# Will this change to a Trainium2 kernel pass its check?

The kernel runs 3 model parts in a row (vith, minicpm2, bitnet) on the 8 cores of one Trainium2 chip. It is written with Tile and Bass and kept as a source tree under src/, which a build step joins into one file. The check builds it, runs it in the instruction-level simulator with the race detector on, and compares the outputs with a reference. The source before the change passes.

## The change

~~~diff
--- a/src/schedule.py
+++ b/src/schedule.py
@@ -38,9 +38,9 @@
     weave(k, "v_oproj1", v_oproj.run(k, V1, banks=banks.HIGH), (warm(k, banks.SUM, 5, 1), 0, 2))
     v_oproj.share(k, V1)
     keys = [(lo, min(60, lo + 8), (0, 1, 3, 4)[i % 4], i % 2 == 0) for i, lo in enumerate(range(0, 60, 8))]
+    weave(k, "v_keys0", b_cache.turns(k, keys[:3]))
     weave(k, "v_norm0", v_norms.second(k, V0), (warm(k, 5, 3, 2), 0, 1))
     v_norms.share(k, V0)
-    weave(k, "v_keys0", b_cache.turns(k, keys[:3]))
     weave(k, "v_norm1", v_norms.second(k, V1), (b_cache.turns(k, keys[3:5]), 1, 1), (warm(k, 5, 3, 2), 0, 1), (m_mlp.clear(k), 3, 1), (m_attention.clear(k), 3, 1))
     v_norms.share(k, V1)
     weave(k, "v_keys1", b_cache.turns(k, keys[5:]), (warm(k, 5, 1, 2), 2, 1))
@@ -65,7 +65,7 @@
     qkv_b, attn = m_qkv.cut(k, B), m_attention.cut(k, (A, B), gap=2)
     weave(k, "m_warm", warm(k, 2, 1, 6))
     weave(k, "m_qkva", m_qkv.cut(k, A, m_qkv.WIDE).steps(), (m_norms.keep_input(k, A), 1, 1), (qkv_b.steps(1), 2, 1), (stream.beside(3), 3, 1))
-    weave(k, "m_attna", attn.steps(6), (qkv_b.steps(), 0, 1), (stream.beside(9, 2), 0, 1), (warm(k, 2, 6, 1), 0, 1))
+    weave(k, "m_attna", attn.steps(6), (qkv_b.steps(), 0, 1), (stream.beside(5, 2), 0, 1), (warm(k, 2, 6, 1), 0, 1))
     weave(k, "m_oproja", m_oproj.run(k, A), (attn.steps(1), 3, 1))
     m_oproj.share(k, A)
     weave(k, "m_firstc", _v1_to_m(k), (attn.steps(2), 0, 2), (m_norms.keep_input(k, B), 3, 1), (warm(k, 0, 4, 1), 0, 1))
@@ -73,18 +73,17 @@
     weave(k, "m_norm2a", m_norms.second(k, A), (attn.steps(2), 0, 1), (m_norms.keep_input(k, C), 2, 1), (warm(k, 0, 4, 1), 0, 1))
     m_norms.share(k, A)
     weave(k, "m_attnb", attn.steps(), (v_output.turn(k, V0, (2, 2)), 0, 1), (warm(k, 0, 3, 2), 0, 1))
-    weave(k, "m_gatea", m_mlp.gate_up(k, A, every=12).steps(), (stream.beside(4), 0, 1))
-    v_output.store(k, V0)
+    weave(k, "m_gatea", m_mlp.gate_up(k, A, every=12).steps(), (stream.beside(5), 0, 1))
     weave(k, "m_downa", m_mlp.down(k, A))
     m_oproj.share(k, A)
     weave(k, "m_oprojb", m_oproj.run(k, B, banks=banks.HIGH))
     m_oproj.share(k, B)
-    weave(k, "m_qkvc", m_qkv.cut(k, C).steps(), (v_output.turn(k, V1, (2, 2)), 0, 1))
+    weave(k, "m_qkvc", m_qkv.cut(k, C).steps(), (v_output.turn(k, V1, (2, 2)), 0, 1), (stream.beside(2), 1, 1))
     k.stage = "m_c"
     weave(k, "b_first", _a_to_bitnet(k), (warm(k, 0, 2, 2), 0, 1))
     b_norms.share(k)
     attn = m_attention.cut(k, (C,))
-    weave(k, "m_attnc0", attn.steps(5), (m_norms.second(k, B, bank=1), 0, 1), (m_output.turn(k, A, (2, 2)), 1, 1), (warm(k, 0, 4, 2), 0, 1))
+    weave(k, "m_attnc0", attn.steps(4), (m_norms.second(k, B, bank=1), 0, 1), (m_output.turn(k, A, (2, 2)), 1, 1), (warm(k, 0, 4, 1), 0, 1))
     m_norms.share(k, B)
     return attn
 def _a_to_bitnet(k):
@@ -92,34 +91,35 @@
     yield from b_norms.first(k, k.dve.count)
 def _bitnet(k, stream, attn):
     k.stage = "b_qkv"
-    weave(k, "b_qkv", b_qkv.run(k), (stream.beside(5, 2, "dve"), 0, 1), (b_norms.keep_input(k), 0, 1))
+    weave(k, "b_qkv", b_qkv.run(k), (attn.steps(1), 2, 1), (stream.beside(3, 2, "dve"), 0, 1), (b_norms.keep_input(k), 0, 1))
     b_qkv.share(k)
     b_norms.slices(k)
     weave(k, "m_attnc1", attn.steps(), (warm(k, 0, 2, 2), 0, 1))
     m_output.store(k, A)
-    v_output.store(k, V1)
-    weave(k, "m_oprojc", m_oproj.run(k, C, banks=banks.WIDE), (stream.beside(3), 6, 1))
+    weave(k, "m_oprojc", m_oproj.run(k, C, banks=banks.WIDE), (stream.beside(3), 0, 2))
     m_oproj.share(k, C)
     k.stage = "b_attn"
     weave(k, "b_rope", b_rope.run(k), (warm(k, 3, 2, 2), 0, 1), (stream.beside(3), 0, 1))
     gate_b = m_mlp.gate_up(k, B, every=8)
-    weave(k, "b_scores", b_scores.run(k, banks.B_KEYS, banks.B_ROWS, banks.B_BACK), (gate_b.steps(6), 0, 1), (stream.beside(4, 2), 0, 1))
+    weave(k, "b_scores", b_scores.run(k, banks.B_KEYS, banks.B_ROWS, banks.B_BACK), (gate_b.steps(6), 0, 1), (stream.beside(3), 0, 1))
     weave(k, "b_mix", b_mix.run(k))
     b_mix.share(k)
     k.stage = "b_oproj"
     weave(k, "m_gateb", gate_b.steps())
     weave(k, "m_norm2c", m_norms.second(k, C), (warm(k, 0, 2, 2), 0, 1))
     m_norms.share(k, C)
-    weave(k, "b_oproj", b_oproj.run(k), (stream.beside(2, 2, "dve"), 0, 1))
+    weave(k, "b_oproj", b_oproj.run(k), (stream.beside(3, 2, "dve"), 0, 1))
     b_oproj.share(k)
     weave(k, "m_downb", m_mlp.down(k, B, banks=banks.WIDE))
     m_oproj.share(k, B)
     weave(k, "b_norm2", b_norms.second(k), (warm(k, 5, 2, 2), 0, 1))
     b_norms.share(k)
+    v_output.store(k, V0)
+    v_output.store(k, V1)
     gate_c = m_mlp.gate_up(k, C, every=12, tables=False)
-    weave(k, "m_gatec0", gate_c.steps(5))
+    weave(k, "m_gatec0", gate_c.steps(5), (stream.beside(2), 3, 1))
     k.stage = "b_mlp"
-    weave(k, "b_gate", b_mlp.gate(k), (stream.beside(3, 2, "dve"), 0, 1))
+    weave(k, "b_gate", b_mlp.gate(k), (stream.beside(4, 2, "dve"), 0, 1))
     weave(k, "m_finb", m_output.finish(k, B))
     weave(k, "b_up", b_mlp.up(k), (m_output.turn(k, B, (2, 7)), 1, 1), (stream.beside(8, 2), 0, 1))
     b_mlp.share(k)
~~~

## Review

The change moves the weave v_keys0 ahead of v_norm0 in src/schedule.py, moves v_output.store for V0 and V1 later, and alters counts of stream.beside and attn.steps. Which file defines the stream?

~~~text
$ grep -rnE 'def beside|def now|def turns?\(|def store|def weave|class |def keep_input|def share' src
src/minicpm2/output.py:14:def turn(k, part, turn_banks, half=None):
src/minicpm2/output.py:18:def store(k, part):
src/minicpm2/output.py:23:def store_last(k, part, half):
src/minicpm2/tables.py:17:def turn(k, turn_banks):
src/minicpm2/mlp.py:59:def share_half(k, part, first):
src/minicpm2/norms.py:8:def share(k, part):
src/minicpm2/norms.py:14:def keep_input(k, part):
src/minicpm2/oproj.py:12:def share(k, part):
src/common/parts.py:2:class Part:
src/common/section.py:3:class Line:
src/common/section.py:13:class Lines:
src/common/section.py:33:def weave(k, name, main, *others):
src/common/arena.py:40:class Split:
src/common/arena.py:50:class Arena:
src/common/cut.py:3:class Cut:
src/common/stream.py:4:class Load:
src/common/stream.py:20:class Stream:
src/common/stream.py:40:    def now(self, count):
src/common/stream.py:44:    def beside(self, count, each=1, behind="pe"):
src/common/rows.py:2:def turn(k, out, y, banks, each=8):
src/common/vectors.py:29:def turn(k, bank):
src/common/attention.py:4:class Unit:
src/common/attention.py:7:class Mix:
src/common/attention.py:30:    def turn(u):
src/common/attention.py:41:    def store(u):
src/common/kernel.py:3:class Kernel:
src/vith/output.py:9:def turn(k, part, turn_banks):
src/vith/output.py:11:def store(k, part):
src/vith/embed.py:21:def turn(k):
src/vith/norms.py:5:def share(k, part):
src/vith/oproj.py:13:def share(k, part):
src/build.py:43:class Module:
src/build.py:112:            self.edit(n.lineno, line.index(n.name.encode(), line.index(b"class " if isinstance(n, ast.ClassDef) else b"def ", n.col_offset) + 4), n.name, self.prefix + n.name)
src/bitnet/down.py:17:def store(k):
src/bitnet/mix.py:23:def share(k):
src/bitnet/mlp.py:35:def share(k):
src/bitnet/cache.py:2:def turns(k, jobs):
src/bitnet/scores.py:5:class _Half:
src/bitnet/scores.py:23:    def turn(self):
src/bitnet/qkv.py:18:def share(k):
(43 lines in all)
~~~

The definition grep placed stream.beside at src/common/stream.py line 44. How does the stream issue its loads, on which queue, and what guards a load against readers of its destination?

~~~text
$ cat -n src/common/stream.py | sed -n '1,80p'
1	from src.common.arena import Split
2	from src.common.section import section
3	RING = 6
4	class Load:
5	    def __init__(self, name, src, stage, view=lambda t: t[:], cut=1, piece=0):
6	        self.name, self.src, self.stage, self.view, self.cut, self.piece = name, src, stage, view, cut, piece
7	    def pieces(self):
8	        return [(self, i) for i in range(self.cut)]
9	    def operands(self, k, i):
10	        buffer, src = k.sb[self.name], self.src(k)
11	        if isinstance(buffer, Split):
12	            dst = self.view(buffer.pieces[self.piece + i])
13	            return dst, src if self.cut == 1 else src[:, i * dst.shape[1] : (i + 1) * dst.shape[1]], (self.name, self.piece + i)
14	        dst = self.view(buffer)
15	        if self.cut == 1:
16	            return dst, src, self.name
17	        n = dst.shape[1]
18	        lo, hi = i * n // self.cut, (i + 1) * n // self.cut
19	        return dst[:, lo:hi], src[:, lo:hi], self.name
20	class Stream:
21	    def __init__(self, k, loads, stages):
22	        self.k, self.stages = k, stages
23	        self.queue = [piece for load in loads for piece in load.pieces()]
24	        self.issued, self.counts = 0, {}
25	        self.ring = [k.tc.alloc_semaphore(f"load{i}") for i in range(RING)]
26	    def _issue(self):
27	        k, (load, i) = self.k, self.queue.pop(0)
28	        assert self.stages.index(load.stage) <= self.stages.index(k.stage), f"{load.name} is not due in {k.stage}"
29	        if self.counts.get("section") is not k.done:
30	            self.counts = {"section": k.done}
31	        slot = self.issued % RING
32	        sem, before = self.ring[slot], self.counts.get(slot, 0)
33	        if before:
34	            k.nc.sync.wait_ge(sem, before)
35	        dst, src, thing = load.operands(k, i)
36	        k.nc.sync.dma_start(dst, src).then_inc(sem, 16)
37	        self.counts[slot] = before + 16
38	        k.done.setdefault((sem, before + 16), []).extend(t[:] for t in k.sb.tensors(thing))
39	        self.issued += 1
40	    def now(self, count):
41	        for _ in range(count):
42	            with section(self.k, f"load_{self.issued}"):
43	                self._issue()
44	    def beside(self, count, each=1, behind="pe"):
45	        k = self.k
46	        line = getattr(k, behind)
47	        while not line.count:
48	            yield
49	        while count > 0:
50	            k.nc.sync.wait_ge(line.sem, line.count)
51	            for _ in range(min(each, count)):
52	                self._issue()
53	            count -= each
54	            yield
~~~

src/common/stream.py lines 26 to 39 assert that a load is due no later than the current stage, and take the stream's six ring semaphores in turn, with counts that restart in each section; beside, at lines 44 to 54, waits on the count of the line named by behind. Where is the list of loads built, and where are k.done and the stage lists used?

~~~text
$ grep -rnE 'Load\(|Stream\(|k\.done|\.done\b|STAGES|k\.stage|Arena\(|RING' src
src/main.py:8:from src.schedule import STAGES, run
src/main.py:15:    arena = Arena(nc, consts.ENTRIES + vectors.ENTRIES + norm.ENTRIES + vith.ENTRIES + minicpm2.ENTRIES + bitnet.ENTRIES, vith.SPLITS | minicpm2.SPLITS | bitnet.SPLITS, STAGES)
src/main.py:20:        run(k, Stream(k, vith.LOADS + bitnet.KEYS + minicpm2.LOADS + bitnet.LOADS, STAGES))
src/minicpm2/plan.py:65:    Load("m_wqkv", _tiles("minicpm2_w_q", cols=slice(0, 128)), "v_qkv", _part(0, 128)),
src/minicpm2/plan.py:66:    Load("m_wqkv", _tiles("minicpm2_w_k"), "v_qkv", _part(128, 192)),
src/minicpm2/plan.py:67:    Load("m_wqkv", _tiles("minicpm2_w_q", cols=slice(128, 192)), "v_qkv", _part(192, 256)),
src/minicpm2/plan.py:68:    Load("m_wqkv", _tiles("minicpm2_w_v"), "v_qkv", _part(256, 320)),
src/minicpm2/plan.py:69:    Load("m_wo01", lambda k: k.ins["minicpm2_w_o"][0:128, :], "v_attn"),
src/minicpm2/plan.py:70:    Load("m_wo2", lambda k: k.ins["minicpm2_w_o"][128:192, :], "v_attn", lambda t: t[0:64, :]),
src/minicpm2/plan.py:71:    Load("m_wgate", _tiles("minicpm2_w_gate"), "v_attn", cut=4),
src/minicpm2/plan.py:72:    Load("m_wup", _tiles("minicpm2_w_up"), "v_attn", cut=4),
src/minicpm2/plan.py:73:    Load("m_wdown", lambda k: k.ins["minicpm2_w_down"][0:384, :].rearrange("(t p) m -> p t m", p=128), "v_attn", cut=3),
src/minicpm2/plan.py:74:    Load("m_wdown", lambda k: k.ins["minicpm2_w_down"][384:480, :], "v_attn", lambda t: t[32:128, 0, :], piece=3),
src/minicpm2/attention.py:43:    p, stat = [f"m_p{i}" for i in range(attention.RING)], [f"m_stat{i}" for i in range(attention.RING)]
src/schedule.py:8:STAGES = ["start", "v_qkv", "v_attn", "v_mlp", "m_ab", "m_c", "b_qkv", "b_attn", "b_oproj", "b_mlp", "tail", "end"]
src/schedule.py:29:    k.stage = "v_qkv"
src/schedule.py:32:    k.stage = "v_attn"
src/schedule.py:47:    k.stage = "v_mlp"
src/schedule.py:64:    k.stage = "m_ab"
src/schedule.py:83:    k.stage = "m_c"
src/schedule.py:94:    k.stage = "b_qkv"
src/schedule.py:103:    k.stage = "b_attn"
src/schedule.py:109:    k.stage = "b_oproj"
src/schedule.py:121:    k.stage = "b_mlp"
src/schedule.py:127:    k.stage = "tail"
src/schedule.py:141:    k.stage = "start"
src/common/section.py:27:    k.done = {}
src/common/section.py:28:    with k.tc.tile_critical(name=name, done=k.done):
src/common/section.py:32:                k.done.setdefault((line.sem, line.count), [])
src/common/stream.py:3:RING = 6
src/common/stream.py:25:        self.ring = [k.tc.alloc_semaphore(f"load{i}") for i in range(RING)]
src/common/stream.py:28:        assert self.stages.index(load.stage) <= self.stages.index(k.stage), f"{load.name} is not due in {k.stage}"
src/common/stream.py:29:        if self.counts.get("section") is not k.done:
src/common/stream.py:30:            self.counts = {"section": k.done}
src/common/stream.py:31:        slot = self.issued % RING
src/common/stream.py:38:        k.done.setdefault((sem, before + 16), []).extend(t[:] for t in k.sb.tensors(thing))
src/common/attention.py:3:RING = 3
src/common/attention.py:16:        return unit, sb[p[u % RING]][0 : unit.rows, :], sb[stat[u % RING]][0 : unit.rows, :]
src/common/attention.py:26:        cut.mark(("peak", u), "dve", dve.reduce_max(st[:, 0:1], ps, axis=X, negate=True), bank, stat[u % RING])
src/common/attention.py:27:        cut.wait(act, ("peak", u), ("turn", u - RING))
(61 lines in all)
~~~

The grep placed Arena in src/main.py line 15 and the load order vith.LOADS, bitnet.KEYS, minicpm2.LOADS, bitnet.LOADS at line 20, with the minicpm2 loads at src/minicpm2/plan.py lines 65 to 74. What are the loads and the placements of src/bitnet/plan.py, if that file exists?

~~~text
$ cat -n src/bitnet/plan.py | sed -n '1,80p'
1	from src.bitnet.config import COLS, DIM, HALF, HEADS, HID, HIDDEN, HID_TILES, KV, KV_COLS, MINE, OUT_COLS, PAIRS, PAST, Q_COLS, QKV, SEQS, TILES, WIDTH
2	from src.common.hw import BF16, CORES, F32, MESH
3	from src.common.stream import Load
4	SHARDS = {
5	    **{f"bitnet_w_{n}": (None, MESH) for n in ("q", "k", "v", "o", "gate", "up", "down")},
6	    "bitnet_k_past": (MESH, None, None, None),
7	    "bitnet_v_past": (MESH, None, None, None),
8	}
9	ENTRIES = [
10	    ("b_kraw", (128, PAIRS, DIM), BF16, "v_qkv", "v_mlp"),
11	    ("b_kt", (128, PAIRS, PAST), BF16, "v_attn", "b_attn"),
12	    ("b_v", (128, PAIRS, DIM), BF16, "m_ab", "b_attn"),
13	    ("b_wqkv", (128, TILES, QKV), BF16, "m_ab", "b_qkv"),
14	    ("b_wo", (128, TILES, OUT_COLS), BF16, "b_qkv", "b_oproj"),
15	    ("b_wgate", (128, TILES, HIDDEN), BF16, "b_attn", "tail"),
16	    ("b_wup", (128, TILES, HIDDEN), BF16, "b_oproj", "tail"),
17	    ("b_wdown", (HID, CORES * HID_TILES, OUT_COLS), BF16, "b_mlp", "end"),
18	    ("b_trig", (128, 2), BF16, "start", "v_qkv"),
19	    ("b_sgn", (128, 2), F32, "start", "v_qkv"),
20	    ("b_rot", (128, 128), BF16, "start", "b_attn"),
21	    ("b_x", (128, TILES, MINE), F32, "m_c", "tail"),
22	    ("b_h", (128, TILES, MINE), BF16, "m_c", "tail"),
23	    ("b_hall", (128, CORES, TILES * MINE), BF16, "m_ab", "tail"),
24	    ("b_ht", (128, TILES, SEQS), BF16, "b_qkv", "tail"),
25	    ("b_xtok", (MINE, WIDTH), BF16, "m_c", "b_attn"),
26	    ("b_xs", (SEQS, OUT_COLS), BF16, "m_ab", "tail"),
27	    ("b_x1s", (SEQS, OUT_COLS), F32, "b_oproj", "end"),
28	    ("b_qkv", (SEQS, QKV), BF16, "b_qkv", "b_attn"),
29	    ("b_mine", (MINE, CORES * QKV), BF16, "m_c", "b_mlp"),
30	    ("b_t", (128, QKV * CORES // DIM, MINE), BF16, "b_attn", "b_attn"),
31	    ("b_q", (128, HEADS, MINE), BF16, "b_attn", "b_attn"),
32	    ("b_k", (128, KV, MINE), F32, "b_attn", "b_attn"),
33	    ("b_prod", (128, COLS), F32, "b_attn", "b_attn"),
34	    ("b_st", (128, COLS), F32, "b_attn", "b_attn"),
35	    ("b_p", (HALF, 2, PAST + 2), BF16, "b_attn", "b_attn"),
36	    ("b_stat", (HALF, 8), F32, "b_attn", "b_attn"),
37	    ("b_pt", (128, COLS), BF16, "b_attn", "b_attn"),
38	    ("b_pn", (1, COLS), BF16, "b_attn", "b_attn"),
39	    ("b_mnew", (128, COLS), F32, "b_attn", "b_attn"),
40	    ("b_mix", (128, HEADS, MINE), BF16, "b_attn", "b_oproj"),
41	    ("b_y", (SEQS, OUT_COLS), BF16, "b_oproj", "b_oproj"),
42	    ("b_relu", (SEQS, HIDDEN), F32, "b_mlp", "tail"),
43	    ("b_hid", (SEQS, HIDDEN), BF16, "b_mlp", "tail"),
44	    ("b_hidt", (HID, HID_TILES * SEQS), BF16, "b_mlp", "end"),
45	    ("b_hidall", (HID, CORES, HID_TILES * SEQS), BF16, "b_mlp", "end"),
46	    ("b_out", (SEQS, OUT_COLS), BF16, "b_mlp", "end"),
47	    ("b_outall", (SEQS, CORES, OUT_COLS), BF16, "b_mlp", "end"),
48	]
49	SPLITS = {"b_kraw": 6, "b_v": 6, "b_wo": 5, "b_wgate": 5, "b_wup": 5, "b_wdown": 8}
50	def _tiles(name, p=128):
51	    return lambda k: k.ins[name][:, :].rearrange("(t p) m -> p t m", p=p)
52	def _part(lo, hi):
53	    return lambda t: t[:, :, lo:hi]
54	def _pairs(name):
55	    return lambda k: k.ins[name][:, :, :, :].rearrange("b h s e -> s (b h) e")
56	KV_END = Q_COLS + KV_COLS
57	KEYS = [Load("b_kraw", _pairs("bitnet_k_past"), "v_qkv", cut=6)]
58	LOADS = [
59	    Load("b_wqkv", _tiles("bitnet_w_q"), "m_ab", _part(0, Q_COLS), cut=5),
60	    Load("b_wqkv", _tiles("bitnet_w_k"), "m_ab", _part(Q_COLS, KV_END)),
61	    Load("b_wqkv", _tiles("bitnet_w_v"), "m_ab", _part(KV_END, QKV)),
62	    Load("b_v", _pairs("bitnet_v_past"), "m_ab", cut=6),
63	    Load("b_wo", _tiles("bitnet_w_o"), "b_qkv", cut=5),
64	    Load("b_wgate", _tiles("bitnet_w_gate"), "b_attn", cut=5),
65	    Load("b_wup", _tiles("bitnet_w_up"), "b_oproj", cut=5),
66	    Load("b_wdown", _tiles("bitnet_w_down", HID), "b_mlp", cut=8),
67	]
~~~

src/bitnet/plan.py lines 9 to 67 give each tensor listed there a first and a last stage and each load listed there a due stage. The moved store stage is now b_oproj instead of m_ab and b_qkv. Which tiles does v_output.turn write, which does v_output.store read, and what does v_output.to_dram read later?

~~~text
$ cat -n src/vith/output.py | sed -n '1,40p'
1	from src.common import banks, exchange, residual, rows
2	from src.common.parts import A, B, C, V0
3	from src.vith.config import WIDTH
4	def _rows(k, part):
5	    return k.sb[f"rows{part.name}"][:, 0:WIDTH]
6	def finish(k, part):
7	    n = part.name
8	    yield from residual.add(k, k.sb[f"v_x{n}"][:], k.sb[f"v_rs{n}"][:], banks.SUM, copy16=k.sb[f"v_y{n}"][:], keep=False)
9	def turn(k, part, turn_banks):
10	    yield from rows.turn(k, _rows(k, part), k.sb[f"v_y{part.name}"][:], turn_banks)
11	def store(k, part):
12	    exchange.rows_everywhere(k, k.dram["v_out"][:, :], _rows(k, part), (A, B) if part is V0 else (C,))
13	def to_dram(k):
14	    k.nc.sync.dma_start(k.outs[0][:, :], k.dram["v_out"][:, :], cond=k.is_rank0)
~~~

src/vith/output.py lines 4 to 14 show that turn writes and store reads the tile rows of the part, and that to_dram copies v_out to the output. Which interval do these rows tiles have, and who else uses them or exchange.rows_everywhere?

~~~text
$ grep -rnE 'rows\{|"rows|rows_everywhere|v_out|m_out"|_rows\(k|b_xs|b_mine' src
src/main.py:10:RECEIVERS = ("v_hall", "v_rs", "m_hall", "m_rs", "b_hall", "b_mine", "b_xs", "b_hidall", "b_outall", "m_rowsall")
src/main.py:17:    k.dram = {"v_out": nc.dram_tensor("v_out", [512, 1280], BF16, addr_space="Shared"), "m_out": nc.dram_tensor("m_out", [512, 1536], BF16, addr_space="Shared")}
src/minicpm2/output.py:4:def _rows(k, part):
src/minicpm2/output.py:5:    return k.sb[{"a": "m_rowsa", "b": "rows0", "c": "rows1"}[part.name]][0 : part.width, :]
src/minicpm2/output.py:6:def _half_rows(k, first):
src/minicpm2/output.py:7:    return (k.sb["rows1"] if first else k.sb["rows2"])[:, 0 : WIDTH // 2]
src/minicpm2/output.py:16:    out = _rows(k, part) if half is None else _half_rows(k, half)
src/minicpm2/output.py:19:    exchange.rows_everywhere(k, k.dram["m_out"][:, :], _rows(k, part), (part,))
src/minicpm2/output.py:22:    k.nc.sync.dma_start(k.outs[1][rows, :], k.dram["m_out"][rows, :], cond=k.is_rank0)
src/minicpm2/output.py:27:    exchange.gather(k, rows_all, _half_rows(k, half))
src/minicpm2/plan.py:34:    ("rows0", (32, WIDTH), BF16, "m_ab", "end"),
src/minicpm2/plan.py:35:    ("rows1", (32, WIDTH), BF16, "m_ab", "end"),
src/minicpm2/plan.py:36:    ("rows2", (32, WIDTH // 2), BF16, "tail", "end"),
src/schedule.py:7:from src.vith import attention as v_attention, embed, mlp as v_mlp, norms as v_norms, oproj as v_oproj, output as v_output, qkv as v_qkv
src/schedule.py:57:    yield from v_output.finish(k, V0)
src/schedule.py:61:    yield from v_output.finish(k, V1)
src/schedule.py:75:    weave(k, "m_attnb", attn.steps(), (v_output.turn(k, V0, (2, 2)), 0, 1), (warm(k, 0, 3, 2), 0, 1))
src/schedule.py:77:    v_output.store(k, V0)
src/schedule.py:82:    weave(k, "m_qkvc", m_qkv.cut(k, C).steps(), (v_output.turn(k, V1, (2, 2)), 0, 1))
src/schedule.py:100:    v_output.store(k, V1)
src/schedule.py:129:    v_output.to_dram(k)
src/common/exchange.py:18:def rows_everywhere(k, out, rows, parts):
src/vith/output.py:4:def _rows(k, part):
src/vith/output.py:5:    return k.sb[f"rows{part.name}"][:, 0:WIDTH]
src/vith/output.py:10:    yield from rows.turn(k, _rows(k, part), k.sb[f"v_y{part.name}"][:], turn_banks)
src/vith/output.py:12:    exchange.rows_everywhere(k, k.dram["v_out"][:, :], _rows(k, part), (A, B) if part is V0 else (C,))
src/vith/output.py:14:    k.nc.sync.dma_start(k.outs[0][:, :], k.dram["v_out"][:, :], cond=k.is_rank0)
src/bitnet/rope.py:11:        tr = nc.tensor.transpose(ps[:, s * MINE : (s + 1) * MINE], sb["b_mine"][:, s * DIM : (s + 1) * DIM], sb["ident"][0:MINE, 0:MINE])
src/bitnet/rope.py:24:        pe=[*B_ROPE, "b_mine", "ident", "b_rot", "b_t"],
src/bitnet/plan.py:26:    ("b_xs", (SEQS, OUT_COLS), BF16, "m_ab", "tail"),
src/bitnet/plan.py:29:    ("b_mine", (MINE, CORES * QKV), BF16, "m_c", "b_mlp"),
src/bitnet/qkv.py:19:    exchange.sequences_to_owner(k, k.sb["b_mine"][:], k.sb["b_qkv"][:], Q_COLS)
src/bitnet/norms.py:22:    exchange.columns_to_owner(k, k.sb["b_xs"][:], k.sb["b_xtok"][:])
src/bitnet/norms.py:27:        tr = nc.tensor.transpose(ps[:, t * MINE : (t + 1) * MINE], sb["b_mine"][:, t * 128 : (t + 1) * 128], sb["ident"][0:MINE, 0:MINE])
src/bitnet/norms.py:30:    k.finish(pe=[SUM, "b_mine", "ident"], dve=[SUM, "b_x"])
src/bitnet/oproj.py:16:    k.dve.mark(nc.vector.tensor_tensor(sb["b_x1s"][:], ps, sb["b_xs"][:], op=ALU.add))
src/bitnet/oproj.py:17:    k.finish(pe=[B_OPROJ, "b_ht", "b_wo"], dve=[B_OPROJ, "b_ht", "b_hall", "b_xs", "b_x1s"], act=[B_OPROJ, "b_ht", "b_hall", "b_y"])
src/bitnet/oproj.py:20:    exchange.rows_to_owner(k, k.sb["b_mine"][:, 0:WIDTH], k.sb["b_y"][:])
~~~

src/minicpm2/plan.py lines 34 and 35 keep rows0 and rows1 from m_ab to end, and m_output line 5 reuses rows0 for part B and rows1 for part C. How does exchange.rows_everywhere at src/common/exchange.py line 18 send rows, and with which waits or semaphores?

~~~text
$ cat -n src/common/exchange.py | sed -n '1,70p'
1	from contextlib import contextmanager
2	from src.common.hw import CORES, GROUP
3	SEMS = 48
4	@contextmanager
5	def opened(k, receivers):
6	    outs = [(k.sb[r] if isinstance(r, str) else r)[:] for r in receivers]
7	    with k.tc.collective(replica_groups=GROUP, shared_outs=outs, sems=SEMS) as k.cc:
8	        k.slots = iter(k.cc.sems)
9	        yield
10	def _move(k, out, calls, how):
11	    got = next(k.slots)
12	    n = sum(k.cc.remote_dma_broadcast_einops(dst, src, remote_sem=got, **{how: pattern}) for dst, src, pattern in calls)
13	    k.cc.wait_inc(got, n, acquire=[out])
14	def gather(k, out, mine):
15	    _move(k, out, [(out, mine, "R p f -> S p R f")], "repeat")
16	def swap(k, out, parts):
17	    _move(k, out, [(out, parts, "R p S f -> S p R f")], "rearrange")
18	def rows_everywhere(k, out, rows, parts):
19	    calls, at = [], 0
20	    for part in parts:
21	        calls.append((out[part.cols, :], rows[at : at + part.width, :], "R p f -> S (R p) f"))
22	        at += part.width
23	    _move(k, out, calls, "repeat")
24	def sequences_to_owner(k, mine, qkv, q_cols):
25	    q_end = CORES * q_cols
26	    q = mine[:, 0:q_end].rearrange("a (r f) -> a r f", r=CORES)
27	    kv = mine[:, q_end:].rearrange("a (c r f) -> a c r f", c=2, r=CORES)
28	    _move(k, mine, [
29	        (q, qkv[:, 0:q_cols], "R (S a) f -> S a R f"),
30	        (kv, qkv[:, q_cols:].rearrange("n (c f) -> n c f", c=2), "R (S a) c f -> S a c R f"),
31	    ], "rearrange")
32	def rows_to_owner(k, mine, cols):
33	    _move(k, mine, [(mine.rearrange("a (r f) -> a r f", r=CORES), cols, "R (S a) f -> S a R f")], "rearrange")
34	def columns_to_owner(k, mine, rows):
35	    _move(k, mine, [(mine, rows, "R a (S f) -> S (R a) f")], "rearrange")
~~~

rows_everywhere takes one slot of k.cc and a wait_inc. Hazards opened: bank sharing of attn.steps(1) with b_qkv, the later v_output stores, the stream order, and loads due late. How does src/common/cut.py handle steps across sections?

~~~text
$ cat -n src/common/cut.py | sed -n '1,80p'
1	from src.common.section import wait
2	_END = object()
3	class Cut:
4	    def __init__(self, k, body):
5	        self.k, self.marks, self.uses, self.flush = k, {}, {}, lambda: None
6	        self.body, self.over = body(self), False
7	    def mark(self, key, engine, inst, *used):
8	        line = getattr(self.k, engine)
9	        self.marks[key] = line, line.mark(inst)
10	        for thing in used:
11	            self.uses[engine, thing] = line.count
12	        return line.count
13	    def wait(self, engine, *keys):
14	        for key in keys:
15	            if key in self.marks:
16	                wait(engine, *self.marks[key])
17	    def count(self, key):
18	        return self.marks[key][1]
19	    def _leave(self):
20	        self.flush()
21	        for (engine, thing), count in self.uses.items():
22	            self.k.used(getattr(self.k, engine), count, thing)
23	        self.marks, self.uses = {}, {}
24	    def steps(self, n=None):
25	        while n is None or n > 0:
26	            if next(self.body, _END) is _END:
27	                self.over = True
28	                break
29	            n = None if n is None else n - 1
30	            yield
31	        self._leave()
~~~

src/common/cut.py lines 19 to 31 hand on the uses collected so far when a call of steps ends. src/bitnet/qkv.py was named by grep with share at line 18. Which banks, tiles, engines and waits does b_qkv.run use, now that one attention step is woven into it?

~~~text
$ cat -n src/bitnet/qkv.py | sed -n '1,40p'
1	from src.bitnet import product
2	from src.bitnet.config import Q_COLS, QKV, SEQS
3	from src.common import exchange
4	from src.common.banks import B_QKV
5	from src.common.section import wait
6	def run(k):
7	    nc, sb = k.nc, k.sb
8	    ready = product.spread(k, sb["b_ht"][:], sb["b_hall"][:])
9	    yield
10	    ps = k.bank(B_QKV, SEQS, QKV)
11	    v = yield from product.run(k, ps, sb["b_ht"], sb["b_wqkv"], ready)
12	    wait(nc.vector, k.pe, v)
13	    v = k.dve.mark(nc.vector.tensor_copy(sb["b_qkv"][:, 0:Q_COLS], ps[:, 0:Q_COLS]))
14	    wait(nc.scalar, k.dve, v)
15	    k.act.mark(nc.scalar.copy(sb["b_qkv"][:, Q_COLS:], ps[:, Q_COLS:]))
16	    k.finish(pe=[B_QKV, "b_ht", "b_wqkv"], dve=[B_QKV, "b_ht", "b_hall", "b_qkv"], act=[B_QKV, "b_ht", "b_hall", "b_qkv"])
17	    yield
18	def share(k):
19	    exchange.sequences_to_owner(k, k.sb["b_mine"][:], k.sb["b_qkv"][:], Q_COLS)
~~~

The schedule names banks.HIGH, WIDE, SUM and the B_ names without printing numbers. Which PSUM banks do they hold in src/common/banks.py?

~~~text
$ cat -n src/common/banks.py | sed -n '1,40p'
1	PRODUCTS = (0, 1)
2	WIDE = (0, 1, 3, 4)
3	HIGH = (3, 4, 5, 6)
4	SUM = 2
5	LN_STAT = 7
6	SCORES = (3, 4, 5)
7	TURNS = (6, 7)
8	B_QKV, B_OPROJ = 0, 7
9	B_ROPE = (0, 1)
10	B_KEYS, B_ROWS, B_BACK = (2, 3), (4, 5), (6, 7)
11	B_MIX = (7, 5)
12	B_GATE, B_UP, B_HID = 4, 5, 6
13	B_DOWN = 7
~~~

src/common/attention.py was named by grep with RING 3 at line 3. Which steps, marks and waits does the shared attention code add to the cut?

~~~text
$ cat -n src/common/attention.py | sed -n '1,70p'
1	from src.common import banks
2	from src.common.hw import ALU, FN, X
3	RING = 3
4	class Unit:
5	    def __init__(self, rows, keys, score, starts, store, reads, out):
6	        self.rows, self.keys, self.score, self.starts, self.store, self.reads, self.out = rows, keys, score, starts, store, reads, out
7	class Mix:
8	    def __init__(self, products, take, reads, out):
9	        self.products, self.take, self.reads, self.out = products, take, reads, out
10	def run(cut, units, p, stat, mixes, by_act):
11	    k = cut.k
12	    pe, dve, act, sb = k.nc.tensor, k.nc.vector, k.nc.scalar, k.sb
13	    n, pending = len(units), []
14	    def views(u):
15	        unit = units[u]
16	        return unit, sb[p[u % RING]][0 : unit.rows, :], sb[stat[u % RING]][0 : unit.rows, :]
17	    def score(u):
18	        bank = banks.SCORES[u % 3]
19	        cut.wait(pe, ("exp", u - 3))
20	        cut.mark(("score", u), "pe", units[u].score(k.bank(bank, units[u].rows, units[u].keys)), bank, *units[u].reads)
21	    def peak(u):
22	        unit, w, st = views(u)
23	        bank = banks.SCORES[u % 3]
24	        ps = k.bank(bank, unit.rows, unit.keys)
25	        cut.wait(dve, ("score", u))
26	        cut.mark(("peak", u), "dve", dve.reduce_max(st[:, 0:1], ps, axis=X, negate=True), bank, stat[u % RING])
27	        cut.wait(act, ("peak", u), ("turn", u - RING))
28	        exp = act.activation(w[:, 0 : unit.keys], ps, FN.Exp, bias=st[:, 0:1], accum_out=st[:, 1:2])
29	        cut.mark(("exp", u), "act", exp, bank, p[u % RING], stat[u % RING])
30	    def turn(u):
31	        unit, w, st = views(u)
32	        cut.wait(dve, ("exp", u))
33	        cut.mark(("sum", u), "dve", dve.reciprocal(st[:, 2:3], st[:, 1:2]), stat[u % RING])
34	        cut.wait(dve, ("sum", u))
35	        cut.mark(("norm", u), "dve", dve.tensor_scalar(w[:, 0 : unit.keys], w[:, 0 : unit.keys], st[:, 2:3], None, op0=ALU.mult), stat[u % RING], p[u % RING])
36	        cut.wait(pe, ("free", u % 2), ("norm", u))
37	        ps = k.bank16(banks.TURNS[u % 2], 128, len(unit.starts) * unit.rows)
38	        for c, at in enumerate(unit.starts):
39	            tr = pe.transpose(ps[:, c * unit.rows : (c + 1) * unit.rows], w[:, at : at + 128], sb["ident"][0 : unit.rows, 0 : unit.rows])
40	        cut.mark(("turn", u), "pe", tr, banks.TURNS[u % 2], p[u % RING], "ident")
41	    def store(u):
42	        unit, bank = units[u], banks.TURNS[u % 2]
43	        src = k.bank16(bank, 128, len(unit.starts) * unit.rows).rearrange("p (c n) -> p c n", n=unit.rows)
44	        name, engine, copy = ("act", act, act.copy) if by_act(u) else ("dve", dve, dve.tensor_copy)
45	        cut.wait(engine, ("turn", u))
46	        cut.mark(("stored", u), name, copy(unit.store, src), bank, unit.out)
47	        cut.marks["free", u % 2] = cut.marks["stored", u]
48	    def mix(u):
49	        cut.wait(pe, ("stored", u - 1), ("stored", u))
50	        cut.mark(("mixed", u), "pe", mixes[u].products(banks.TURNS[u % 2]), banks.TURNS[u % 2], *mixes[u].reads)
51	        pending.append(u)
52	    def take_mixes():
53	        while pending:
54	            u = pending.pop(0)
55	            cut.wait(act, ("mixed", u))
56	            cut.mark(("taken", u), "act", mixes[u].take(banks.TURNS[u % 2]), banks.TURNS[u % 2], mixes[u].out)
57	            cut.marks["free", u % 2] = cut.marks["taken", u]
58	    def have(u):
59	        return 0 <= u < n and units[u] is not None
60	    cut.flush = take_mixes
61	    if have(0):
62	        score(0)
63	    for step in range(n + 2):
64	        if have(step + 1):
65	            score(step + 1)
66	        if have(step):
67	            peak(step)
68	        take_mixes()
69	        yield
70	        if have(step - 1):
~~~

b_qkv uses bank 0 and attention banks 3 to 7. b_qkv.run delegates to product.spread and product.run, imported from src/bitnet at line 1 of qkv.py. Do those return captured counts, or read line.count after other generators may have advanced it?

~~~text
$ cat -n src/bitnet/product.py | sed -n '1,50p'
1	from src.bitnet.config import MINE, TILES
2	from src.common.section import wait
3	CUT = 12
4	def spread(k, out, gathered):
5	    src = gathered.rearrange("p r (t n) -> p t r n", n=MINE)
6	    dst = out.rearrange("p t (r n) -> p t r n", n=MINE)
7	    first = k.dve.mark(k.nc.vector.tensor_copy(dst[:, 0:CUT], src[:, 0:CUT]))
8	    second = k.act.mark(k.nc.scalar.copy(dst[:, CUT:TILES], src[:, CUT:TILES]))
9	    return {0: (k.dve, first), CUT: (k.act, second)}
10	def run(k, ps, x, w, ready=None, every=5):
11	    pe = k.nc.tensor
12	    for t in range(TILES):
13	        if ready and t in ready:
14	            wait(pe, *ready[t])
15	        mm = pe.matmul(ps, lhsT=x[:, t, :], rhs=w[:, t, :], start=t == 0, stop=t == TILES - 1)
16	        if t % every == every - 1 and t < TILES - 1:
17	            k.pe.mark(mm)
18	            yield
19	    return k.pe.mark(mm)
~~~

product.py lines 7 to 19 capture counts. The rows0 reuse stays open. Does the check accept the changed kernel?

## Verdict

1. The change delays loads, weaves one attention step into b_qkv and moves both v_output stores after b_norm2.
2. Loads: stream.py line 28 asserts due stages. From m_attna the old counts 9+4+5+3+3+4+2+3+8 and the new 5+5+2+3+3+3+3+3+2+4+8 both give 41. By plan order, b_wqkv is issued by m_qkvc, b_v by m_oprojc, b_wo by b_scores, b_wgate by m_gatec0 and b_wup by b_gate. m_gatec0 runs in b_oproj, where b_wup is due. Closed for stages.
3. Attention step: b_qkv holds bank 0 (banks.py line 8), attention holds SCORES 3 to 5 and TURNS 6 and 7. cut.py lines 19 to 23 list uses on leaving; product.py captures its counts. m_attnc1 still ends in b_qkv. Closed.
4. Stores: rows0 and rows1 live to end (minicpm2/plan.py lines 34 and 35), and the stores precede m_output.turn of B in b_up and v_output.to_dram.
5. Heaviest risk: rows0 is overwritten in b_up soon after its send. exchange.py line 12 passes no local_sem, so Tile likely tracks source completion. No line read proves it; weighed as open but likely safe.

Forecast: passes.

## The check

~~~text
tile_stack_vith_minicpm2_bitnet.py: 51 modules, 1851 lines
Relative error of output 0 in the simulator: 3.357e-03
Relative error of output 1 in the simulator: 3.805e-03
Relative error of output 2 in the simulator: 6.495e-03
1 passed
~~~

## What the pass rests on

The check passed with errors 3.357e-03, 3.805e-03 and 6.495e-03. The late store of V0 reads rows0, which m_output.turn for B rewrites in b_up. How many rows of rows0 does each part use, by the widths in src/common/parts.py?

~~~text
$ cat -n src/common/parts.py | sed -n '1,40p'
1	from src.common.hw import CORES
2	class Part:
3	    def __init__(self, name, slot, width, first):
4	        self.name = name
5	        self.slot, self.width = slot, width
6	        self.first, self.count = first, CORES * width
7	        self.end = first + self.count
8	        self.cols = slice(first, self.end)
9	        self.slots = slice(slot, slot + width)
10	V0 = Part("0", 0, 32, 0)
11	V1 = Part("1", 32, 32, 256)
12	HALVES = (V0, V1)
13	A = Part("a", 0, 12, 0)
14	B = Part("b", 12, 20, 96)
15	C = Part("c", 32, 32, 256)
16	THIRDS = (A, B, C)
17	def home(part):
18	    half = V0 if part.slot < 32 else V1
19	    return half, slice(part.slot - half.slot, part.slot - half.slot + part.width)
~~~

Parts A and B have widths 12 and 20, V0 has 32, so B can cover at most rows 0 to 19 of rows0. Which rows and columns does rows.turn write into its out view, and through which engines?

~~~text
$ cat -n src/common/rows.py | sed -n '1,30p'
1	from src.common.section import wait
2	def turn(k, out, y, banks, each=8):
3	    nc, tiles, n = k.nc, y.shape[1], y.shape[2]
4	    free = {}
5	    for i, (b, lo) in enumerate(zip(banks, range(0, tiles, each))):
6	        w = min(each, tiles - lo)
7	        if b in free:
8	            wait(nc.tensor, *free[b])
9	        ps = k.bank16(b, n, w * 128)
10	        for t in range(w):
11	            tr = nc.tensor.transpose(ps[:, t * 128 : (t + 1) * 128], y[:, lo + t, :], k.sb["ident"][:])
12	        v = k.pe.mark(tr)
13	        name, line, engine, copy = ("act", k.act, nc.scalar, nc.scalar.copy) if i % 2 == 0 else ("dve", k.dve, nc.vector, nc.vector.tensor_copy)
14	        wait(engine, k.pe, v)
15	        free[b] = line, line.mark(copy(out[:, lo * 128 : (lo + w) * 128], ps))
16	        k.finish(pe=["ident", b, *k.named(y)], **{name: [b, *k.named(out)]})
17	        yield
~~~

src/common/rows.py lines 5 to 16 transpose each tile of y into 128 columns of out, so turn for B in b_up, with banks (2, 7), rewrites rows 0 to 19 of rows0 over its columns. The question is what the check reports once the store of V0 is placed after that turn, with nothing else altered.

The pass likely rests on v_output.store(k, V0) standing before b_up, because minicpm2/output.py line 5 maps part B to rows0, the tile that holds the ViT rows of V0. A store placed after b_up likely sends the new rows. With widths 12 and 20, rows 0 to 19 of 32 then carry MiniCPM values of part B to v_out. Output 0 should be wrong, without a race or a deadlock.

~~~diff
--- a/src/schedule.py
+++ b/src/schedule.py
@@ -114,7 +114,6 @@
     m_oproj.share(k, B)
     weave(k, "b_norm2", b_norms.second(k), (warm(k, 5, 2, 2), 0, 1))
     b_norms.share(k)
-    v_output.store(k, V0)
     v_output.store(k, V1)
     gate_c = m_mlp.gate_up(k, C, every=12, tables=False)
     weave(k, "m_gatec0", gate_c.steps(5), (stream.beside(2), 3, 1))
@@ -123,6 +122,7 @@
     weave(k, "m_finb", m_output.finish(k, B))
     weave(k, "b_up", b_mlp.up(k), (m_output.turn(k, B, (2, 7)), 1, 1), (stream.beside(8, 2), 0, 1))
     b_mlp.share(k)
+    v_output.store(k, V0)
     m_output.store(k, B)
     k.stage = "tail"
     m_output.to_dram(k, A, B)
~~~

Wrong values are likely: the build and the run should end, output 0 should exceed the tolerance because rows 0 to 19 of each core's V0 rows hold part B of MiniCPM, and outputs 1 and 2 should stay correct.

~~~text
tile_stack_vith_minicpm2_bitnet.py: 51 modules, 1851 lines
Relative error of output 0 in the simulator: 7.431e-01
Relative error of output 1 in the simulator: 3.805e-03
Relative error of output 2 in the simulator: 6.495e-03
E   AssertionError: relative error 7.431441e-01 > 2e-2 in output 0
E   assert 0.7431440847287843 < 0.02
1 failed
~~~

## Why

By src/minicpm2/output.py line 5, m_output.turn for part B writes into rows0, the tile from which v_output.store sends the ViT rows of V0. The changed schedule moves that store from after m_gatea to after b_norm2, still ahead of b_up, where the turn of B rewrites rows 0 to 19. With only that store moved behind b_up, output 0 failed at a relative error of 7.431e-01, while outputs 1 and 2 kept 3.805e-03 and 6.495e-03. The runs do not isolate the later loads, the later store of V1, the attention step woven into b_qkv or the earlier v_keys0, nor what orders the overwrite of rows0 against its send. With the store of V0 traced before the turn of B into rows0 the check passed, and with it traced after that turn output 0 was wrong.

Read before the verdict: src/common/stream.py:1-80, src/bitnet/plan.py:1-80, src/vith/output.py:1-40, src/common/exchange.py:1-70, src/common/cut.py:1-80, src/bitnet/qkv.py:1-40, src/common/banks.py:1-40, src/common/attention.py:1-70, src/bitnet/product.py:1-50.
